# Will this change to a Trainium2 kernel pass its check?

The kernel runs 3 model parts in a row (beit, dsv2, gptneo) on the 8 cores of one Trainium2 chip. It is written with Tile and Bass and kept as a source tree under src/, which a build step joins into one file. The check builds it, runs it in the instruction-level simulator with the race detector on, and compares the outputs with a reference. The source before the change passes.

## The change

~~~diff
--- a/src/beit/norm.py
+++ b/src/beit/norm.py
@@ -1,18 +1,19 @@
 from src.beit.config import D, EPS, KT, OWN, T, TT
 from src.common import norms
-from src.common.banks import TURN, WIDE
+from src.common.banks import TURN
 from src.common.types import ALU, BF
 def run(env):
     nc, sb = env.nc, env.sb
-    for pair in ((0, 1), (2, 3)):
-        for t, (mean, rstd) in zip(pair, norms.rows_mean_rstd(env, [sb[f"beit.in{t}"] for t in pair], D, EPS)):
-            nc.vector.tensor_scalar(sb[f"beit.xn{t}"][:], sb[f"beit.in{t}"][:], mean, rstd, ALU.subtract, ALU.mult)
+    for t in range(TT):
+        ((mean, rstd),) = norms.rows_mean_rstd(env, [sb[f"beit.in{t}"]], D, EPS)
+        nc.vector.tensor_scalar(sb[f"beit.xn{t}"][:], sb[f"beit.in{t}"][:], mean, rstd, ALU.subtract, ALU.mult)
     env.vec.turn("beit")
     for j in range(KT):
-        ps = env.ps.take(WIDE, (T,), BF)
+        ps = env.ps.take(TURN, (T,), BF)
         for t in range(TT):
             nc.tensor.transpose(ps[:, t * 128 : (t + 1) * 128], sb[f"beit.xn{t}"][:, j * 128 : (j + 1) * 128], env.k["eye"])
         env.evac.affine(sb["beit.hT"][:, j, :], ps[:], env.vec("beit.g_a", j), env.vec("beit.b_a", j))
+        yield
 def own(env):
     nc, sb = env.nc, env.sb
     ps = env.ps.take(TURN, (KT, OWN), BF)
--- a/src/beit/plan.py
+++ b/src/beit/plan.py
@@ -5,14 +5,15 @@
 from src.common.types import BF, F32, SHARE
 BUFS = [
     *vectors.bufs("beit", VECTORS, "dsv2.hand"),
-    *(Buf(f"beit.in{t}", (D,), BF, "start", "beit.norm") for t in range(TT)),
-    *(Buf(f"beit.xn{t}", (D,), BF, "beit.norm", "beit.norm") for t in range(TT)),
-    Buf("beit.hT", (KT, T), BF, "beit.norm", "beit.qkv"),
+    *(Buf(f"beit.in{t}", (D,), BF, "start", "beit.qkv") for t in range(TT)),
+    *(Buf(f"beit.xn{t}", (D,), BF, "beit.qkv", "beit.qkv") for t in range(TT)),
+    Buf("beit.hT", (KT, T), BF, "beit.qkv", "beit.qkv"),
     *(Buf(f"beit.w_{n}", (KT, 128), BF, "start", "beit.qkv") for n in "qkv"),
-    Buf("beit.x_own", (D,), BF, "start", "beit.norm", OWN),
-    Buf("beit.base_a", (KT, OWN), F32, "beit.norm", "dsv2.hand"),
+    Buf("beit.x_own", (D,), BF, "beit.qkv", "beit.attention", OWN),
+    Buf("beit.base_a", (KT, OWN), F32, "beit.attention", "dsv2.hand"),
     Buf("beit.qT", (T,), BF, "beit.qkv", "beit.attention"),
     Buf("beit.kT", (T,), BF, "beit.qkv", "beit.attention"),
+    Buf("beit.vT", (T,), BF, "beit.qkv", "beit.attention"),
     Buf("beit.v", (TT, HEADS * DH), BF, "beit.qkv", "beit.attention"),
     Buf("beit.bias", (HEADS, SPAN), BF, "start", "beit.attention"),
     *(Buf(f"beit.p{i}", (T,), BF, "beit.attention", "beit.attention") for i in range(4)),
@@ -38,8 +39,8 @@
     ins = env.ins
     whole = lambda tile: tile[:]
     blocks = lambda ap: ap.rearrange("(j p) n -> p j n", p=128)
-    out = [Load(f"beit.in{t}", whole, ins["beit_x"][t * 128 : (t + 1) * 128, :]) for t in range(TT)]
-    out += vectors.loads("beit", VECTORS, ins)
+    out = [Load(f"beit.in{t}", whole, ins["beit_x"][t * 128 : (t + 1) * 128, :], ("sync", "scalar")[t % 2]) for t in range(TT)]
+    out += vectors.loads("beit", VECTORS, ins, "scalar")
     out += [Load(f"beit.w_{n}", whole, blocks(ins[f"beit_w_{n}"][:, :])) for n in "qkv"]
     out.append(Load("beit.bias", whole, windows(ins["beit_pos_bias"])))
     out.append(Load("beit.w_o", whole, blocks(ins["beit_w_o"][:, :])))
--- a/src/beit/qkv.py
+++ b/src/beit/qkv.py
@@ -1,18 +1,21 @@
 from src.beit.config import KT, SCALE, T, TT
-from src.common.banks import WIDE
-from src.common.matmul import accumulate
-from src.common.types import ACT, ALU
+from src.common.banks import TURN, WIDE
+from src.common.types import ACT, ALU, BF
 def run(env):
     nc, sb, hT = env.nc, env.sb, env.sb["beit.hT"]
-    for n in "qk":
-        ps = env.ps.take(WIDE, (T,))
-        accumulate(nc, ps[:], [(sb[f"beit.w_{n}"][:, j, :], hT[:, j, :]) for j in range(KT)])
-        if n == "q":
-            nc.vector.tensor_scalar(sb["beit.qT"][:], ps[:], env.vec("beit.b_q"), SCALE, ALU.add, ALU.mult)
-        else:
-            nc.scalar.activation(sb["beit.kT"][:], ps[:], ACT.Identity, bias=env.vec("beit.b_k"))
-    ps = env.ps.take(WIDE, (TT, 128))
+    q, k, vT = (env.ps.take(WIDE, (T,)) for _ in range(3))
+    yield
+    for j in range(KT):
+        for ps, n in ((q, "q"), (k, "k"), (vT, "v")):
+            nc.tensor.matmul(ps[:], lhsT=sb[f"beit.w_{n}"][:, j, :], rhs=hT[:, j, :], start=j == 0, stop=j == KT - 1)
+        yield
+    nc.vector.tensor_scalar(sb["beit.qT"][:], q[:], env.vec("beit.b_q"), SCALE, ALU.add, ALU.mult)
+    nc.scalar.activation(sb["beit.kT"][:], k[:], ACT.Identity, bias=env.vec("beit.b_k"))
+    env.evac.copy(sb["beit.vT"][:], vT[:])
+def values(env):
+    nc, sb = env.nc, env.sb
+    ps = env.ps.take(TURN, (TT, 128), BF)
     for t in range(TT):
-        accumulate(nc, ps[:, t, :], [(hT[:, j, t * 128 : (t + 1) * 128], sb["beit.w_v"][:, j, :]) for j in range(KT)])
+        nc.tensor.transpose(ps[:, t, :], sb["beit.vT"][:, t * 128 : (t + 1) * 128], env.k["eye"])
     env.evac.copy(sb["beit.v"][:], ps[:])
 
--- a/src/common/consts.py
+++ b/src/common/consts.py
@@ -2,10 +2,12 @@
 from src.common.types import ALU, AX, BF, F32, P
 COLS = {"eye": P, "flip": P, "turn": P, "mask": P, "ones": P, "fold": 16, "twin": P, "twin_turn": P}
 NEVER = -(2.0**100)
-BUFS = [Buf("const.all", (sum(COLS.values()),), BF, "start", "end"), Buf("const.wide", (P + 1,), F32, "start", "neo.attention")]
+BUFS = [Buf("const.all", (sum(COLS.values()),), BF, "start", "end"), Buf("const.wide", (P + 1,), F32, "start", "neo.attention"), Buf("const.idle", (512,), BF, "start", "end")]
 class Consts:
     def __init__(self, nc, arena):
         self.all, self.start, at = arena["const.all"], {}, 0
+        self.idle = arena["const.idle"]
+        nc.vector.memset(self.idle[:], 0.0)
         for n, c in COLS.items():
             self.start[n], at = at, at + c
         nc.gpsimd.memset(self["eye"], 0.0)
--- a/src/common/stream.py
+++ b/src/common/stream.py
@@ -1,15 +1,26 @@
 from typing import NamedTuple
 from src.common.order import after
-RING = 40
+RING = 48
 PIECE = 1024
+LIMIT = 1 << 20
 class Load(NamedTuple):
     buf: str
     dst: object
     src: object
+    queue: str = "sync"
+class Piece(NamedTuple):
+    buf: str
+    dst: object
+    src: object
+    queue: str
+    bytes: int
 def cut(load, tile):
     dst, n = load.dst(tile), load.src.shape[-1]
     k = next(k for k in range(min(n, PIECE), 0, -1) if n % k == 0)
-    return [(dst[..., c : c + k], load.src[..., c : c + k]) for c in range(0, n, k)]
+    size = 2 * k
+    for s in dst.shape[:-1]:
+        size *= s
+    return [Piece(load.buf, dst[..., c : c + k], load.src[..., c : c + k], load.queue, size) for c in range(0, n, k)]
 class Stream:
     def __init__(self, env, loads):
         self.env, self.waiting, self.turn = env, {}, 0
@@ -20,15 +31,28 @@
         loads = self.waiting.pop(stage, ())
         if not loads:
             return
-        pieces = [(load.buf, dst, src) for load in loads for dst, src in cut(load, self.env.sb[load.buf])]
+        pieces = [piece for load in loads for piece in cut(load, self.env.sb[load.buf])]
         names = list(dict.fromkeys(load.buf for load in loads))
         assert len(names) <= RING
         sems = {name: self.sems[(self.turn + i) % RING] for i, name in enumerate(names)}
         self.turn += len(names)
-        done = {(sems[name], 16 * sum(buf == name for buf, _, _ in pieces)): [self.env.sb[name][:]] for name in names}
+        done = {(sems[name], 16 * sum(p.buf == name for p in pieces)): [self.env.sb[name][:]] for name in names}
         with self.env.tc.tile_critical(name=f"stream_{stage.replace('.', '_')}", done=done) as section:
-            for buf, dst, src in pieces:
-                self.env.nc.sync.dma_start(dst, src).then_inc(sems[buf], 16)
+            self._start(pieces, sems)
         if gate is not None:
             after(self.env.tc, section, gate)
+    def _start(self, pieces, sems):
+        nc, count, flying, waited = self.env.nc, {}, [], {}
+        for p in pieces:
+            if p.queue == "sync":
+                while sum(f.bytes for f, _ in flying) + p.bytes > LIMIT and flying:
+                    first, value = flying.pop(0)
+                    waited[first.buf] = value
+                for buf, value in waited.items():
+                    nc.sync.wait_ge(sems[buf], value)
+                waited = {}
+            count[p.buf] = count.get(p.buf, 0) + 16
+            getattr(nc, p.queue).dma_start(p.dst, p.src).then_inc(sems[p.buf], 16)
+            if p.queue == "sync":
+                flying.append((p, count[p.buf]))
 
--- a/src/common/vectors.py
+++ b/src/common/vectors.py
@@ -5,10 +5,10 @@
 def bufs(layer, columns, last):
     n = sum(c[2] for c in columns)
     return [Buf(f"{layer}.vec_rows", (128,), BF, "start", last, n), Buf(f"{layer}.vec", (n,), F32, "start", last)]
-def loads(layer, columns, ins):
+def loads(layer, columns, ins, queue="sync"):
     out, at = [], 0
     for _, source, n in columns:
-        out.append(Load(f"{layer}.vec_rows", lambda tile, at=at, n=n: tile[at : at + n], ins[source][:].rearrange("(j p) -> j p", p=128)))
+        out.append(Load(f"{layer}.vec_rows", lambda tile, at=at, n=n: tile[at : at + n], ins[source][:].rearrange("(j p) -> j p", p=128), queue))
         at += n
     return out
 class Vectors:
--- /dev/null
+++ b/src/common/warm.py
@@ -0,0 +1,7 @@
+from src.common.banks import SMALL
+def spin(env, count, columns=512):
+    ps = env.ps.take(SMALL, (512,))
+    idle = env.k.idle
+    for _ in range(count):
+        env.nc.tensor.matmul(ps[:, :columns], lhsT=idle[:, :128], rhs=idle[:, :columns], start=True, stop=True)
+
--- a/src/dsv2/plan.py
+++ b/src/dsv2/plan.py
@@ -10,7 +10,7 @@
     Buf("dsv2.w_kv", (2, KH, KVW), BF, "start", "dsv2.hand"),
     Buf("dsv2.wf_q", (KH, QW), BF, "beit.ffn", "dsv2.attention"),
     *(Buf(f"dsv2.{n}", (TT, 32), BF, "start", "beit.ffn") for n in ("cos", "sin")),
-    *(Buf(f"dsv2.{n}_own", (32,), BF, "start", "beit.ffn", OWN) for n in ("cos", "sin")),
+    *(Buf(f"dsv2.{n}_own", (32,), BF, "beit.qkv", "beit.ffn", OWN) for n in ("cos", "sin")),
     Buf("dsv2.wide", (TT, 128), BF, "beit.ffn", "beit.ffn"),
     *(Buf(f"dsv2.{n}T", (T,), BF, "beit.ffn", "dsv2.attention") for n in ("cos", "sin")),
     *(Buf(f"dsv2.{n}_ownT", (OWN,), BF, "beit.ffn", "dsv2.hand") for n in ("cos", "sin")),
--- a/src/schedule.py
+++ b/src/schedule.py
@@ -6,7 +6,7 @@
 from src.beit import project as beit_project
 from src.beit import qkv as beit_qkv
 from src.beit.config import ORDER
-from src.common import norms
+from src.common import norms, warm
 from src.common.order import chain, pipeline, weave
 from src.common.order import run as run_all
 from src.common.types import BF, ENG
@@ -27,21 +27,23 @@
 from src.gptneo import project as neo_project
 from src.gptneo import qkv as neo_qkv
 PHASES = [
-    "start", "beit.norm", "beit.qkv", "beit.attention", "beit.ffn", "dsv2.hand", "dsv2.attention", "dsv2.norm",
+    "start", "beit.qkv", "beit.attention", "beit.ffn", "dsv2.hand", "dsv2.attention", "dsv2.norm",
     "dsv2.experts", "neo.cache", "neo.attention", "end",
 ]
 def first_half(env):
     env.phase("start")
-    env.load_own([*beit_plan.own_loads(env), *dsv2_plan.own_loads(env)])
     norms.load_tables(env)
-    env.phase("beit.norm")
-    beit_norm.run(env)
-    beit_norm.own(env)
+    warm.spin(env, 18)
     env.phase("beit.qkv")
     with env.ex.open("beit", [env.sb[n] for n in (*beit_plan.LANDING, *dsv2_plan.HANDED)], 18):
-        beit_qkv.run(env)
+        weave(beit_norm.run(env), beit_qkv.run(env))
+        env.load_own([*beit_plan.own_loads(env), *dsv2_plan.own_loads(env)])
         env.phase("beit.attention")
-        pipeline([beit_attention.run(env, t) for t in ORDER])
+        attention = [beit_attention.run(env, t) for t in ORDER]
+        next(attention[0])
+        beit_qkv.values(env)
+        pipeline(attention)
+        beit_norm.own(env)
         run_all(beit_project.run(env, 0), beit_project.run(env, 1))
         env.tc.no_sync_barrier()
         env.phase("beit.ffn", env.marks["beit.project0"])
~~~

## Review

The change rewrites phases, streaming waits, PSUM bank choices and weaving. The first question is how the phases run in order and what stands around the changed calls in src/schedule.py.

~~~text
$ cat -n src/schedule.py | sed -n '1,80p'
1	from src.beit import attention as beit_attention
2	from src.beit import ffn as beit_ffn
3	from src.beit import finish as beit_finish
4	from src.beit import norm as beit_norm
5	from src.beit import plan as beit_plan
6	from src.beit import project as beit_project
7	from src.beit import qkv as beit_qkv
8	from src.beit.config import ORDER
9	from src.common import norms
10	from src.common.order import chain, pipeline, weave
11	from src.common.order import run as run_all
12	from src.common.types import BF, ENG
13	from src.dsv2 import attention as dsv2_attention
14	from src.dsv2 import experts as dsv2_experts
15	from src.dsv2 import finish as dsv2_finish
16	from src.dsv2 import fold as dsv2_fold
17	from src.dsv2 import hand as dsv2_hand
18	from src.dsv2 import lift as dsv2_lift
19	from src.dsv2 import plan as dsv2_plan
20	from src.dsv2 import project as dsv2_project
21	from src.dsv2 import query as dsv2_query
22	from src.gptneo import attention as neo_attention
23	from src.gptneo import cache as neo_cache
24	from src.gptneo import finish as neo_finish
25	from src.gptneo import norm as neo_norm
26	from src.gptneo import plan as neo_plan
27	from src.gptneo import project as neo_project
28	from src.gptneo import qkv as neo_qkv
29	PHASES = [
30	    "start", "beit.norm", "beit.qkv", "beit.attention", "beit.ffn", "dsv2.hand", "dsv2.attention", "dsv2.norm",
31	    "dsv2.experts", "neo.cache", "neo.attention", "end",
32	]
33	def first_half(env):
34	    env.phase("start")
35	    env.load_own([*beit_plan.own_loads(env), *dsv2_plan.own_loads(env)])
36	    norms.load_tables(env)
37	    env.phase("beit.norm")
38	    beit_norm.run(env)
39	    beit_norm.own(env)
40	    env.phase("beit.qkv")
41	    with env.ex.open("beit", [env.sb[n] for n in (*beit_plan.LANDING, *dsv2_plan.HANDED)], 18):
42	        beit_qkv.run(env)
43	        env.phase("beit.attention")
44	        pipeline([beit_attention.run(env, t) for t in ORDER])
45	        run_all(beit_project.run(env, 0), beit_project.run(env, 1))
46	        env.tc.no_sync_barrier()
47	        env.phase("beit.ffn", env.marks["beit.project0"])
48	        env.vec.turn("dsv2")
49	        dsv2_fold.tables(env)
50	        dsv2_fold.run(env)
51	        U = lambda t: beit_ffn.run(env, t)
52	        H = lambda t: chain(beit_finish.run(env, t), dsv2_hand.run(env, t - 1))
53	        pipeline([U(1), U(2), U(3)])
54	        env.phase("dsv2.hand", env.marks["beit.up1"])
55	        weave(H(1), U(0))
56	        pipeline([H(2), H(3), beit_finish.run(env, 0)], lag=3)
57	def second_half(env):
58	    env.phase("dsv2.attention")
59	    env.landing["beit_rows"] = env.nc.dram_tensor("beit_rows", [8, 64, 1024], BF)
60	    env.landing["dsv2_rows"] = env.nc.dram_tensor("dsv2_rows", [3, 8, 16, 2048], BF)
61	    landing = [*(env.sb[n] for n in (*dsv2_plan.LANDING, *neo_plan.LANDING)), *env.landing.values()]
62	    with env.ex.open("dsv2", landing, 16):
63	        block = lambda a: chain(*(stage(env, a) for stage in (dsv2_query.run, dsv2_lift.run, dsv2_attention.run, dsv2_project.run)))
64	        N = lambda a: dsv2_project.norm(env, a)
65	        run_all(block(0))
66	        weave(block(1), chain(block(2)))
67	        env.phase("dsv2.norm", env.marks["dsv2.lift2"])
68	        run_all(N(0), N(1), N(2))
69	        beit_finish.output(env)
70	        env.phase("dsv2.experts")
71	        U = lambda a, *columns: dsv2_experts.up(env, a, *columns)
72	        D, F = (lambda a: dsv2_experts.down(env, a)), (lambda a: dsv2_finish.run(env, a))
73	        run_all(U(0, range(0, 3)))
74	        weave(neo_cache.run(env), U(0, range(3, 7)))
75	        env.phase("neo.cache", env.marks["dsv2.up0"])
76	        run_all(D(0), U(2), D(2))
77	        weave(F(0), U(1, range(0, 4)))
78	        run_all(neo_norm.run(env))
79	        run_all(U(1, range(4, 7)))
80	        env.phase("neo.attention")
~~~

The question of this read is how semaphores, the ring of them and the gate were set in src/common/stream.py before the change.

~~~text
$ cat -n src/common/stream.py | sed -n '1,33p'
1	from typing import NamedTuple
2	from src.common.order import after
3	RING = 40
4	PIECE = 1024
5	class Load(NamedTuple):
6	    buf: str
7	    dst: object
8	    src: object
9	def cut(load, tile):
10	    dst, n = load.dst(tile), load.src.shape[-1]
11	    k = next(k for k in range(min(n, PIECE), 0, -1) if n % k == 0)
12	    return [(dst[..., c : c + k], load.src[..., c : c + k]) for c in range(0, n, k)]
13	class Stream:
14	    def __init__(self, env, loads):
15	        self.env, self.waiting, self.turn = env, {}, 0
16	        self.sems = [env.tc.alloc_semaphore(f"stream{i}") for i in range(RING)]
17	        for load in loads:
18	            self.waiting.setdefault(env.sb.bufs[load.buf].first, []).append(load)
19	    def issue(self, stage, gate=None):
20	        loads = self.waiting.pop(stage, ())
21	        if not loads:
22	            return
23	        pieces = [(load.buf, dst, src) for load in loads for dst, src in cut(load, self.env.sb[load.buf])]
24	        names = list(dict.fromkeys(load.buf for load in loads))
25	        assert len(names) <= RING
26	        sems = {name: self.sems[(self.turn + i) % RING] for i, name in enumerate(names)}
27	        self.turn += len(names)
28	        done = {(sems[name], 16 * sum(buf == name for buf, _, _ in pieces)): [self.env.sb[name][:]] for name in names}
29	        with self.env.tc.tile_critical(name=f"stream_{stage.replace('.', '_')}", done=done) as section:
30	            for buf, dst, src in pieces:
31	                self.env.nc.sync.dma_start(dst, src).then_inc(sems[buf], 16)
32	        if gate is not None:
33	            after(self.env.tc, section, gate)
~~~

src/common/stream.py lines 26 to 31 give one semaphore per buffer and no waits. Hazards: partial waits on a buffer's semaphore while later pieces fly, shared bytes after phase changes. Do loads in src/dsv2/plan.py have several pieces per buffer?

~~~text
$ cat -n src/dsv2/plan.py | sed -n '1,74p'
1	from src.common import vectors
2	from src.common.arena import Buf
3	from src.common.stream import Load
4	from src.common.types import BF, F32, SHARE
5	from src.dsv2.hand import BLOCKS
6	from src.dsv2.config import D, EXPERT, HEADS, HID, KH, KL, KT, KVW, LIFTW, MT, OWN, QW, SHARED, T, TT, VECTORS
7	BUFS = [
8	    *vectors.bufs("dsv2", VECTORS, "dsv2.norm"),
9	    Buf("dsv2.w_q", (2, KH, QW), BF, "start", "beit.ffn"),
10	    Buf("dsv2.w_kv", (2, KH, KVW), BF, "start", "dsv2.hand"),
11	    Buf("dsv2.wf_q", (KH, QW), BF, "beit.ffn", "dsv2.attention"),
12	    *(Buf(f"dsv2.{n}", (TT, 32), BF, "start", "beit.ffn") for n in ("cos", "sin")),
13	    *(Buf(f"dsv2.{n}_own", (32,), BF, "start", "beit.ffn", OWN) for n in ("cos", "sin")),
14	    Buf("dsv2.wide", (TT, 128), BF, "beit.ffn", "beit.ffn"),
15	    *(Buf(f"dsv2.{n}T", (T,), BF, "beit.ffn", "dsv2.attention") for n in ("cos", "sin")),
16	    *(Buf(f"dsv2.{n}_ownT", (OWN,), BF, "beit.ffn", "dsv2.hand") for n in ("cos", "sin")),
17	    Buf("dsv2.latT_own", (TT, BLOCKS, SHARE), BF, "dsv2.hand", "dsv2.attention"),
18	    Buf("dsv2.qT", (HEADS, T), BF, "dsv2.attention", "dsv2.attention"),
19	    *(Buf(f"dsv2.q_raw{i}", (128,), BF, "dsv2.attention", "dsv2.attention") for i in range(2)),
20	    *(Buf(f"dsv2.q_norm{i}", (128,), F32, "dsv2.attention", "dsv2.attention") for i in range(2)),
21	    *(Buf(f"dsv2.q_sin{i}", (128,), F32, "dsv2.attention", "dsv2.attention") for i in range(2)),
22	    Buf("dsv2.q_rotT", (T,), BF, "dsv2.attention", "dsv2.attention"),
23	    Buf("dsv2.w_lift", (KL, LIFTW), BF, "start", "dsv2.attention"),
24	    *(Buf(f"dsv2.lat_flat{i}", (KL, 128), BF, "dsv2.attention", "dsv2.attention") for i in range(2)),
25	    Buf("dsv2.kT", (HEADS, T), BF, "dsv2.attention", "dsv2.attention"),
26	    Buf("dsv2.k_rotT", (T,), BF, "dsv2.attention", "dsv2.attention"),
27	    Buf("dsv2.v", (TT, 256), BF, "dsv2.attention", "dsv2.attention"),
28	    *(Buf(f"dsv2.p{i}", (T,), BF, "dsv2.attention", "dsv2.attention") for i in range(4)),
29	    *(Buf(f"dsv2.pT{i}", (HEADS, TT, 128), BF, "dsv2.attention", "dsv2.attention") for i in range(2)),
30	    Buf("dsv2.mixT", (TT, HEADS, 128), BF, "dsv2.attention", "dsv2.attention"),
31	    Buf("dsv2.w_o", (2, D), BF, "start", "dsv2.attention"),
32	    *(Buf(f"dsv2.part{i}", (D,), BF, "dsv2.attention", "neo.attention") for i in range(2)),
33	    Buf("dsv2.x2T", (TT, KT, SHARE), F32, "dsv2.norm", "end"),
34	    Buf("dsv2.h2T", (TT, KT, SHARE), BF, "dsv2.norm", "dsv2.experts"),
35	    Buf("dsv2.gate", (T,), BF, "start", "neo.cache"),
36	    Buf("dsv2.gate_mixed", (T,), BF, "start", "neo.cache"),
37	    Buf("dsv2.w_gate", (KT, HID), BF, "beit.ffn", "neo.cache"),
38	    Buf("dsv2.w_up", (KT, HID), BF, "dsv2.hand", "neo.cache"),
39	    *(Buf(f"dsv2.silu{i}", (128,), BF, "dsv2.experts", "neo.attention") for i in range(3)),
40	    *(Buf(f"dsv2.hid{i}", (MT, 128), BF, "dsv2.experts", "neo.attention") for i in range(2)),
41	    Buf("dsv2.w_down", (MT, D), BF, "dsv2.norm", "neo.attention"),
42	    Buf("dsv2.yT", (TT, KT, SHARE), BF, "dsv2.experts", "end"),
43	    Buf("dsv2.y_rows", (D,), BF, "dsv2.experts", "end", SHARE),
44	    Buf("dsv2.hT", (TT, 8, KH, SHARE), BF, "beit.qkv", "dsv2.attention"),
45	    Buf("dsv2.latT", (TT, 8, BLOCKS, SHARE), BF, "beit.qkv", "dsv2.attention"),
46	    Buf("dsv2.parts", (TT, D), BF, "dsv2.attention", "end"),
47	    Buf("dsv2.h2T_all", (TT, 8, KT, SHARE), BF, "dsv2.attention", "neo.cache"),
48	]
49	HANDED = ("dsv2.hT", "dsv2.latT")
50	LANDING = ("dsv2.parts", "dsv2.h2T_all")
51	def loads(env):
52	    ins = env.ins
53	    whole = lambda tile: tile[:]
54	    blocks = lambda ap: ap.rearrange("(j p) n -> p j n", p=128)
55	    halves = lambda ap: ap.rearrange("(h j p) n -> p h j n", h=2, p=128)
56	    out = vectors.loads("dsv2", VECTORS, ins)
57	    out += [Load(f"dsv2.{n}", whole, ins[f"dsv2_{n}"][:, :].rearrange("(a p) c -> p a c", p=128)) for n in ("cos", "sin")]
58	    out += [Load(f"dsv2.w_{n}", lambda tile, h=h: tile[:, h], halves(ins[f"dsv2_w_{n}"][:, :])[:, h]) for n in ("kv", "q") for h in (0, 1)]
59	    out.append(Load("dsv2.w_lift", whole, blocks(ins["dsv2_w_lift"][:, :])))
60	    out.append(Load("dsv2.w_o", whole, blocks(ins["dsv2_w_o"][:, :])))
61	    gates = ins["dsv2_gates"][:, :].rearrange("t x -> (t x)")
62	    out.append(Load("dsv2.gate", whole, gates.partition_broadcast(128)))
63	    out.append(Load("dsv2.gate_mixed", lambda tile: tile[:64, :], gates.partition_broadcast(64)))
64	    for n, shared in (("gate", "sg"), ("up", "su")):
65	        out.append(Load(f"dsv2.w_{n}", lambda tile: tile[:, :, :EXPERT], blocks(ins[f"dsv2_w_{n}"][0])))
66	        out.append(Load(f"dsv2.w_{n}", lambda tile: tile[:, :, EXPERT:], blocks(ins[f"dsv2_w_{shared}"][:, :])))
67	    down, shared, full = ins["dsv2_w_down"][0], ins["dsv2_w_sd"][:, :], EXPERT // 128
68	    out.append(Load("dsv2.w_down", lambda tile: tile[:, :full, :], blocks(down[: full * 128])))
69	    out.append(Load("dsv2.w_down", lambda tile: tile[:64, full, :], down[full * 128 :]))
70	    out.append(Load("dsv2.w_down", lambda tile: tile[64:, full, :], shared[:64]))
71	    out.append(Load("dsv2.w_down", lambda tile: tile[: SHARED - 64, full + 1, :], shared[64:]))
72	    return out
73	def own_loads(env):
74	    return [(f"dsv2.{n}_own", TT, env.ins[f"dsv2_{n}"][:, :].rearrange("(a s t) c -> s a t c", a=TT, s=8)) for n in ("cos", "sin")]
~~~

src/dsv2/plan.py shows several pieces on one semaphore: vec_rows by line 56, w_kv and w_q as halves by line 58, w_o by line 60 if D exceeds 1024. These sync waits on partial counts are an open hazard. The question is what numbers src/dsv2/config.py gives for D, KH, KVW, QW, KL, LIFTW and VECTORS.

~~~text
$ cat -n src/dsv2/config.py | sed -n '1,16p'
1	from src.common.types import WAY8
2	T, D, HALF = 384, 2048, 1024
3	HEADS, NOPE, ROPE, DV, LORA = 2, 128, 64, 128, 512
4	QW, KVW, LIFTW = HEADS * (NOPE + ROPE), LORA + ROPE, HEADS * (NOPE + DV)
5	EXPERT, SHARED = 704, 176
6	HID = EXPERT + SHARED
7	TT, KH, KT, KL, MT = T // 128, HALF // 128, D // 128, LORA // 128, 7
8	OWN = 48
9	EPS = 1e-6
10	SCALE = 0.093819419
11	SPEC = {
12	    "dsv2_w_q": (None, WAY8), "dsv2_w_lift": (None, WAY8), "dsv2_w_o": (WAY8, None), "dsv2_gates": (None, WAY8),
13	    "dsv2_w_gate": (WAY8, None, None), "dsv2_w_up": (WAY8, None, None), "dsv2_w_down": (WAY8, None, None),
14	    "dsv2_w_sg": (None, WAY8), "dsv2_w_su": (None, WAY8), "dsv2_w_sd": (WAY8, None),
15	}
16	VECTORS = [("g_a", "dsv2_g_a", 2 * KH), ("g_c", "dsv2_g_c", KL), ("g_m", "dsv2_g_m", KT)]
~~~

src/dsv2/config.py gives D 2048, so dsv2.w_o has two pieces of 128*2*1024*2 = 524288 bytes, both in LIMIT; dsv2.gate of 128*384*2 bytes then pops the first and waits for 16 while the second flies. The question here is what the docs on DMA engines say about waits for partial counts of one semaphore with several DMAs outstanding.

~~~text
$ grep -rnE 'outstanding|in flight.*semaphore|semaphore.*in flight|intermediate (value|count)|partial (count|increment)|SemaphoreRace|semaphore race' docs/trainium-docs
(library or docs, not printed)
~~~

The grep pointed to docs/trainium-docs/engines/05-dma-engines.md line 152, where two transfers in flight on one semaphore make an intermediate count ambiguous. The question is what lines 144 to 166 of the DMA page say further.

~~~text
$ cat -n docs/trainium-docs/engines/05-dma-engines.md | sed -n '144,166p'
(library or docs, not printed)
~~~

Line 152 says the count 16 may be reached before the first of two transfers has landed; no printed line shows the detector's condition, so that remains likely only. Next hazard: weave and pipeline order, where hT must be written before it is read. What do lines 1 to 24 of src/common/order.py do?

~~~text
$ cat -n src/common/order.py | sed -n '1,24p'
1	from concourse import mybir
2	SYNC, LATER = (
3	    mybir.DependencyInfo(c, mybir.DependencyReason.DATA) for c in (mybir.DependencyClass.Sync, mybir.DependencyClass.NoSync)
4	)
5	def after(tc, late, early, info=SYNC):
6	    tc.add_manual_dep(late, early.ins.name, info)
7	def run(*threads):
8	    for thread in threads:
9	        for _ in thread:
10	            pass
11	def pipeline(threads, lag=1):
12	    active, threads, step = [], list(threads), 0
13	    while active or threads:
14	        if threads and step % lag == 0:
15	            active.insert(0, threads.pop(0))
16	        active = [t for t in active if next(t, active) is not active]
17	        step += 1
18	def weave(*threads):
19	    active = list(threads)
20	    while active:
21	        active = [t for t in active if next(t, active) is not active]
22	def chain(*threads):
23	    for thread in threads:
24	        yield from thread
~~~

Weave alternates threads so hT column j is written before its matmul. The question here is which PSUM rings and tiles src/beit/attention.py lines 1 to 29 take before the first yield, because the change advances attention[0] once before beit.v is written.

~~~text
$ cat -n src/beit/attention.py | sed -n '1,29p'
1	from src.beit.config import DH, HEADS, T, TT
2	from src.common import softmax
3	from src.common.banks import SMALL, TURN, WIDE
4	from src.common.matmul import accumulate
5	from src.common.types import ALU, BF
6	def run(env, t):
7	    nc, sb = env.nc, env.sb
8	    here, start, pT = slice(t * 128, (t + 1) * 128), 384 - 128 * t, sb[f"beit.pT{t % 2}"]
9	    lanes = [slice(h * DH, (h + 1) * DH) for h in range(HEADS)]
10	    ps, inverse = [sb[f"beit.p{(2 * t + h) % 4}"] for h in range(HEADS)], []
11	    for h in range(HEADS):
12	        s = env.ps.take(WIDE, (T,))
13	        accumulate(nc, s[:], [
14	            (env.k["flip"], sb["beit.bias"][:, h, start : start + T]),
15	            (sb["beit.qT"][lanes[h], here], sb["beit.kT"][lanes[h], :]),
16	        ])
17	        inverse.append(softmax.weights(env, ps[h][:], s[:]))
18	    yield
19	    turned = env.ps.take(TURN, (HEADS, TT, 128), BF)
20	    for h in range(HEADS):
21	        for r in range(TT):
22	            nc.tensor.transpose(turned[:, h, r, :], ps[h][:, r * 128 : (r + 1) * 128], env.k["eye"])
23	        nc.scalar.copy(pT[:, h], turned[:, h])
24	    yield
25	    mix = env.ps.take(SMALL, (128,))
26	    for h in range(HEADS):
27	        accumulate(nc, mix[:, lanes[h]], [(pT[:, h, r, :], sb["beit.v"][:, r, lanes[h]]) for r in range(TT)])
28	        nc.vector.tensor_scalar(sb["beit.mix"][:, t, lanes[h]], mix[:, lanes[h]], inverse[h], None, ALU.mult)
29	    env.ex.swap(sb["beit.mix_all"][:, t], sb["beit.mix"][:, t], "R (S t) c -> S (R t) c")
~~~

Attention's first stage reads no beit.v. The question here is whether src/common/norms.py lines 1 to 43 serve a list of one tile in rows_mean_rstd.

~~~text
$ cat -n src/common/norms.py | sed -n '1,43p'
1	from src.common.banks import SMALL
2	from src.common.matmul import accumulate
3	from src.common.types import ACT, ALU, BF, F32
4	CHUNK = 512
5	def rsqrt(env, v, shape, scale=1.0, eps=0.0):
6	    out = env.small.tile([128, *shape], F32, name="rsqrt")
7	    env.nc.scalar.activation(out[:], v, ACT.Ln, bias=eps, scale=scale)
8	    env.nc.scalar.activation(out[:], out[:], ACT.Exp, scale=-0.5)
9	    return out
10	def rows_mean_rstd(env, tiles, width, eps):
11	    nc, n = env.nc, width // CHUNK
12	    both = env.small.tile([128, len(tiles), 2], F32, name="both")
13	    for i, x in enumerate(tiles):
14	        parts = env.small.tile([128, n, 6], F32, name="parts")
15	        for c in range(n):
16	            nc.vector.bn_stats(out=parts[:, c, :], in_=x[:, c * CHUNK : (c + 1) * CHUNK])
17	        nc.vector.bn_aggr(out=both[:, i, :], in_=parts[:])
18	    r = rsqrt(env, both[:, :, 1], (len(tiles),), eps=eps)
19	    return [(both[:, i, 0:1], r[:, i : i + 1]) for i in range(len(tiles))]
20	def column_sums(env, x):
21	    _, blocks, n = x.shape
22	    ps = env.ps.take(SMALL, (n,))
23	    accumulate(env.nc, ps[:], [(env.k["ones"], x[:, j, :]) for j in range(blocks)])
24	    return ps[:]
25	def squares(env, x):
26	    sq = env.small.tile([128, *x.shape[1:]], BF, name="squares")
27	    env.nc.scalar.activation(sq[:], x, ACT.Square)
28	    return sq[:]
29	def load_tables(env):
30	    env.nc.scalar.preload_act_table_set("natural_log_exp_and_others")
31	def columns_layer_norm(env, out, x, bf, count, eps, gain, bias):
32	    nc, (_, blocks, n) = env.nc, x.shape
33	    over = lambda t: t[:].unsqueeze(1).to_broadcast([128, blocks, n])
34	    mean = env.small.tile([128, n], F32, name="mean")
35	    nc.vector.tensor_scalar(mean[:], column_sums(env, bf), 1.0 / count, None, ALU.mult)
36	    c = env.work.tile([128, blocks, n], F32, name="centered")
37	    nc.vector.tensor_tensor(c[:], x, over(mean), ALU.subtract)
38	    sq = squares(env, c[:])
39	    yield
40	    rstd = rsqrt(env, column_sums(env, sq), (n,), 1.0 / count, eps)
41	    nc.vector.tensor_tensor(c[:], c[:], over(rstd), ALU.mult)
42	    nc.vector.tensor_tensor(c[:], c[:], gain, ALU.mult)
43	    nc.vector.tensor_tensor(out, c[:], bias, ALU.add)
~~~

norms.py lines 10 to 19 serve one tile. The wait on dsv2.w_o is still open. The question is whether the docs grant completion in issue order to transfers of one queue, which would close it.

~~~text
$ grep -rnE 'FIFO|issue order|complete (in|out of) order|out of order|out-of-order' docs/trainium-docs/engines/05-dma-engines.md
(library or docs, not printed)
~~~

The grep pointed to docs/trainium-docs/engines/05-dma-engines.md line 131, on the ordering of a queue that has one ring on each of 16 engines. The question is whether lines 129 to 135 put completion of two transfers of one queue in order across those engines.

~~~text
$ cat -n docs/trainium-docs/engines/05-dma-engines.md | sed -n '129,135p'
(library or docs, not printed)
~~~

No printed line states the detector's rule for such a wait. Does the run report the wait on dsv2.w_o, or any other failure?

## Verdict

1. The change makes sync wait inside the stream section before a piece that would bring the bytes in flight on sync over 1048576, if any fly. Previously stream.py lines 30 to 31 held no waits; consumers used full counts in line 28.
2. dsv2.w_o is (2, 2048), cut at 1024 into two pieces of 128*2*1024*2 = 524288 bytes. The second w_q half, 128*8*384*2 = 786432, is popped for w_lift, 128*4*512*2 = 524288. w_lift and the first w_o piece reach 1048576; the second piece pops w_lift. dsv2.gate, 128*384*2 = 98304, then pops the first w_o piece only.
3. Sync therefore waits for 16 while both pieces fly on one semaphore. By line 152 of the DMA page, early engine completions of the second piece can help to fill that count before the first has fully landed. w_kv and w_q are safe: two of their halves exceed LIMIT, so the second starts after the wait. dsv2.vec_rows is popped whole by w_kv.
4. weave (order.py lines 18 to 21) writes each hT column before its matmuls. attention.py lines 8 to 17 touch no beit.v before the first yield. norms.py lines 10 to 19 accept one tile.
5. Open but lighter: the total SBUF size and Tile's ordering of reused bytes. The detector's rule was not seen, so the report on w_o is likely, and weighs most.

Forecast: semaphore race.

## The check

~~~text
tile_stack_beit_dsv2_gptneo.py: 43 modules, 1227 lines
E   concourse.bass_interp.WorkerRaceCondition: Worker process crashed during simulation: 1 (exit code 1), 2 (exit code 1), 3 (exit code 1), 4 (exit code 1), 5 (exit code 1), 6 (exit code 1), 7 (exit code 1), 8 (exit code 1)
E   Worker 1 raised bass_rust.SemaphoreRace: SP (I-213) waits for semaphore $119 stream18 >= 16, which can be met by SP (I-209) (incremented it to 16) and also by SP (I-211) (incremented it to 32): on hardware the wait may pass after either.
E   (The other workers' errors are in this exception's `raised`, and on stderr.)
1 failed
~~~

## Finding the cause

The run reports a SemaphoreRace: SP I-213 waits for stream18 at 16, and I-209 or I-211 can meet it, as weighed for dsv2.w_o. The question is how the changed src/common/stream.py writes the waits in _start.

~~~text
$ cat -n src/common/stream.py | sed -n '26,58p'
26	        self.env, self.waiting, self.turn = env, {}, 0
27	        self.sems = [env.tc.alloc_semaphore(f"stream{i}") for i in range(RING)]
28	        for load in loads:
29	            self.waiting.setdefault(env.sb.bufs[load.buf].first, []).append(load)
30	    def issue(self, stage, gate=None):
31	        loads = self.waiting.pop(stage, ())
32	        if not loads:
33	            return
34	        pieces = [piece for load in loads for piece in cut(load, self.env.sb[load.buf])]
35	        names = list(dict.fromkeys(load.buf for load in loads))
36	        assert len(names) <= RING
37	        sems = {name: self.sems[(self.turn + i) % RING] for i, name in enumerate(names)}
38	        self.turn += len(names)
39	        done = {(sems[name], 16 * sum(p.buf == name for p in pieces)): [self.env.sb[name][:]] for name in names}
40	        with self.env.tc.tile_critical(name=f"stream_{stage.replace('.', '_')}", done=done) as section:
41	            self._start(pieces, sems)
42	        if gate is not None:
43	            after(self.env.tc, section, gate)
44	    def _start(self, pieces, sems):
45	        nc, count, flying, waited = self.env.nc, {}, [], {}
46	        for p in pieces:
47	            if p.queue == "sync":
48	                while sum(f.bytes for f, _ in flying) + p.bytes > LIMIT and flying:
49	                    first, value = flying.pop(0)
50	                    waited[first.buf] = value
51	                for buf, value in waited.items():
52	                    nc.sync.wait_ge(sems[buf], value)
53	                waited = {}
54	            count[p.buf] = count.get(p.buf, 0) + 16
55	            getattr(nc, p.queue).dma_start(p.dst, p.src).then_inc(sems[p.buf], 16)
56	            if p.queue == "sync":
57	                flying.append((p, count[p.buf]))
~~~

Lines 48 to 52 of src/common/stream.py show that each buffer with popped pieces gets one wait, for the count stored at the issue of the last one popped, while later pieces of the same buffer may stay in flying. Does the check pass once a wait always takes the full issued count of its buffer and drops all its pieces?

The message names a wait of SP for stream18 at 16, which I-209 (to 16) and I-211 (to 32) can both meet. In the start stage the beit loads take stream0 to stream11, and the dsv2 names from vec_rows, cos, sin, w_kv, w_q, w_lift to w_o take stream12 to stream18, so stream18 belongs to dsv2.w_o. Its two pieces of 524288 bytes both fly within LIMIT. For dsv2.gate, of 98304 bytes, src/common/stream.py line 49 pops the first piece alone, and line 52 waits for the value 16 saved in line 57, while the second piece can add to the same semaphore. The change set this off with lines 48 to 52, which wait for single pieces on a semaphore that the whole buffer shares while later pieces of the same buffer stay in flying.

~~~diff
--- a/src/common/stream.py
+++ b/src/common/stream.py
@@ -46,8 +46,9 @@
         for p in pieces:
             if p.queue == "sync":
                 while sum(f.bytes for f, _ in flying) + p.bytes > LIMIT and flying:
-                    first, value = flying.pop(0)
-                    waited[first.buf] = value
+                    first = flying[0][0].buf
+                    waited[first] = count[first]
+                    flying = [f for f in flying if f[0].buf != first]
                 for buf, value in waited.items():
                     nc.sync.wait_ge(sems[buf], value)
                 waited = {}
~~~

The wait before dsv2.gate becomes 32 on stream18, the sum of both issued pieces, so no wait of the stream can be met by different increments. The semaphore race should vanish, and the check likely passes, since no other open hazard was seen to fire.

~~~text
tile_stack_beit_dsv2_gptneo.py: 43 modules, 1228 lines
Relative error of output 0 in the simulator: 3.434e-03
Relative error of output 1 in the simulator: 5.876e-03
Relative error of output 2 in the simulator: 6.497e-03
1 passed
~~~

## Why

In src/common/stream.py the two pieces of dsv2.w_o share one semaphore, stream18. Before dsv2.gate, the changed `_start` popped only the first piece and made SP wait for 16, although the second had already been issued. The run bears this out: SemaphoreRace, SP I-213 waits for stream18 >= 16, which I-209 (to 16) and I-211 (to 32) can both meet. The patch waits for the buffer's count issued so far and drops all its pieces from `flying`; with that edit alone the check passed.

In these runs a stream wait for the first piece's count failed when a second piece on that semaphore had already been issued; what held was a stream loop without waits, or one whose waits took all increments issued so far for the buffer.

Read before the verdict: src/schedule.py:1-80, src/common/stream.py:1-33, src/dsv2/plan.py:1-74, src/dsv2/config.py:1-16, docs/trainium-docs/engines/05-dma-engines.md:144-166, src/common/order.py:1-24, src/beit/attention.py:1-29, src/common/norms.py:1-43, docs/trainium-docs/engines/05-dma-engines.md:129-135.
